# Will this change to a Trainium2 kernel pass its check?

The kernel runs 3 model parts in a row (fastc, vitl, phimoe) on the 8 cores of one Trainium2 chip. It is written with Tile and Bass and kept as a source tree under src/, which a build step joins into one file. The check builds it, runs it in the instruction-level simulator with the race detector on, and compares the outputs with a reference. The source before the change passes.

## The change

~~~diff
--- a/src/fastc/conv.py
+++ b/src/fastc/conv.py
@@ -1,10 +1,9 @@
 from src.common.consts import add_row
-from src.common.engines import section
+from src.common.engines import Banks, section
 from src.common.names import ACT, ALU
 from src.common.norms import Turner, in_turn
 from src.common.warm import keep_warm, stay_warm
 from src.fastc.config import EPS, GROUPS, HALO, ROWS, TAPS, WINDOW
-from src.fastc.ffn import add_bias
 def project(m, f, done, key, w, hT, order):
     nc, pe, dve, made = m.nc, m.pe, m.dve, []
     for g in range(GROUPS):
@@ -25,28 +24,30 @@
     for g in range(GROUPS if key == "b_pw2" else 0):
         done.at(out[g], f.norm.xn[g])
     return out
-def gated(m, f, g, hT):
+def gated(m, f, hT):
     nc, pe, act, dve = m.nc, m.pe, m.act, m.dve
-    (rows, at), first = f.row("b_pw1"), f.late.at["b_pw1"]
-    for bank, half in ((g, 1), (2 + g, 0)):
-        for t in range(4):
-            ps, c = m.arena.bank(bank)[:, t * ROWS : (t + 1) * ROWS], 512 * half + 128 * t
-            for n, k in enumerate(in_turn(4, g == 0)):
-                pe.wait(hT[k])
-                nc.tensor.matmul(ps, lhsT=f.pw1[:, k, c : c + 128], rhs=f.hT[:, g, k, :], start=n == 0, stop=False)
-            last = add_bias(m, ps, f.late.rows, first + 4 * half + t, ROWS)
-        ready = pe.did(last)
-        src = m.arena.bank(bank)[:, 0 : 4 * ROWS].rearrange("p (k t) -> p k t", t=ROWS)
-        if half:
-            act.wait(ready)
-            gate = act.did(nc.scalar.activation(out=f.gate[:, g, :, :], in_=src, func=ACT.Tanh, scale=0.5))
-        else:
-            dve.wait(ready, gate)
-            c = HALO + g * ROWS
-            made = dve.did(nc.vector.scalar_tensor_tensor(f.u[:, :, c : c + ROWS], f.gate[:, g, :, :], 1.0, src, ALU.add, ALU.mult))
+    gates, values, (rows, at) = Banks(m, (0, 1)), Banks(m, (2, 3)), f.row("b_pw1")
+    for t in range(4):
+        b = [gates.take(), values.take()]
+        ps = [m.arena.bank(i)[:, 0:WINDOW] for i in b]
+        nc.tensor.matmul(ps[1], lhsT=rows[:, t * 128 : t * 128 + 128], rhs=m.const.pick[:, at, 0:WINDOW], start=True, stop=False)
+        for j, c in ((0, 512 + t * 128), (1, t * 128)):
+            out = ps[j].rearrange("p (g t) -> p g t", g=GROUPS)
+            for n, k in enumerate(in_turn(4)):
+                pe.wait(hT[0][k], hT[1][k])
+                last = nc.tensor.matmul(out, lhsT=f.pw1[:, k, c : c + 128], rhs=f.hT[:, :, k, :], start=j == 0 and n == 0, stop=n == 3)
+            ready = pe.did(last)
+            if j == 0:
+                act.wait(ready)
+                gate = act.did(nc.scalar.activation(out=f.gate[:, t, :], in_=ps[0], func=ACT.Tanh, scale=0.5, bias=f.gate_bias(t)))
+                gates.give(b[0], gate)
+        dve.wait(ready, gate)
+        made = dve.did(nc.vector.scalar_tensor_tensor(f.u[:, t, HALO : HALO + WINDOW], f.gate[:, t, :], 1.0, ps[1], ALU.add, ALU.mult))
+        values.give(b[1], made)
     dve.wait(made)
-    c = WINDOW if g else HALO
-    return dve.did(nc.vector.tensor_scalar(f.u[:, :, c : c + HALO], f.u[:, :, c : c + HALO], f.mask[:, g : g + 1], None, ALU.mult))
+    for side, c in ((0, HALO), (1, WINDOW)):
+        made = dve.did(nc.vector.tensor_scalar(f.u[:, :, c : c + HALO], f.u[:, :, c : c + HALO], f.mask[:, side : side + 1], None, ALU.mult))
+    return made
 def conv(m, f):
     nc, pe, act, dve, pool, s = m.nc, m.pe, m.act, m.dve, m.pool, f.norm
     xn_block = lambda g: lambda k: s.xn[g][0:ROWS, 128 * k : 128 * k + 128]
@@ -60,12 +61,13 @@
         xn = project(m, f, done, "b_o", f.wo, turned_mix, in_turn(4))
         done.at(pe.now(), f.wo)
         keep_warm(m, 7)
+        hT = []
         for g in range(GROUPS):
             turner.flip(xn_block(g), 4, xn[g])
-            hT = turner.scaled(f.hT[:, g, :, :], 4, lambda k: f.cols("g_c", k), lambda k: f.cols("b_c", k), alone=g == 0)
-            made = gates = gated(m, f, g, hT)
-        tanh = act.now()
-        done.at(tanh, f.gate)
+            keep_warm(m, 3 if g else 6)
+            hT.append(turner.scaled(f.hT[:, g, :, :], 4, lambda k: f.cols("g_c", k), lambda k: f.cols("b_c", k), alone=g == 0))
+        made = gates = gated(m, f, hT)
+        done.at(act.now(), f.gate, m.arena.pairs[0])
         keep_warm(m, 2)
         pe.wait(made, zero)
         conved = []
@@ -80,15 +82,16 @@
         keep_warm(m, 4)
         def turned_dw(g):
             turner.flip(xn_block(g), 4, xn[g])
+            keep_warm(m, 2, 3)
             return turner.scaled(f.hT[:, g, :, :], 4, lambda k: f.cols("g_dw", k), lambda k: f.cols("b_dw", k), ACT.Silu)
         done.at(pe.now(), f.u)
-        done.at(gates, f.gate, f.u)
+        done.at(gates, f.gate, f.u, m.arena.pairs[1])
         pe.wait(xn[1])
         project(m, f, done, "b_pw2", f.pw2, turned_dw, range(4))
         done.at(pe.now(), f.hT)
         stay_warm(m, 7)
-        done.pe = [f.mix_got, m.const.ident, m.const.pick, f.rows, f.late.rows, f.pw1, f.diag, f.pw2, *m.arena.pairs[0:3]]
-        done.act = [f.late.cols, m.arena.pairs[0]]
-        done.dve = [f.x, *s.own(), *s.xn, f.late.cols, f.mask, m.arena.pairs[1]]
+        done.pe = [f.mix_got, m.const.ident, m.const.pick, f.rows, f.pw1, f.diag, f.pw2, *m.arena.pairs[0:3]]
+        done.act = [f.late.cols]
+        done.dve = [f.x, *s.own(), *s.xn, f.late.cols, f.mask]
         done.pool = [s.rstd, s.mv, m.const.half, f.u]
 
--- a/src/fastc/ffn.py
+++ b/src/fastc/ffn.py
@@ -2,55 +2,50 @@
 from src.common.engines import Banks, section
 from src.common.names import ACT, ALU
 from src.common.norms import Turner, in_turn
-from src.common.warm import stay_warm
+from src.common.warm import keep_warm
 from src.fastc.config import GROUPS, HIDDEN, ROWS
-TILES = 6
 def add_bias(m, out, rows, r, n):
     return m.nc.tensor.matmul(out, lhsT=rows[:, :], rhs=m.const.ident[:, r : r + 1].to_broadcast([128, n]), start=False, stop=True)
-def up_group(m, f, g, up, columns, key, hT, banks):
+def up_tiles(m, f, up, tag, hT, banks):
     nc, pe, act, ticks = m.nc, m.pe, m.act, []
-    for first in range(0, 16, TILES):
-        b, n = banks.take(), min(TILES, 16 - first)
-        for t in range(first, first + n):
-            ps = m.arena.bank(b)[:, (t - first) * ROWS : (t - first + 1) * ROWS]
-            for i, k in enumerate(in_turn(4, g == 0)):
-                pe.wait(hT[k])
-                nc.tensor.matmul(ps, lhsT=up[:, k, t * 128 : (t + 1) * 128], rhs=f.hT[:, g, k, :], start=i == 0, stop=False)
-            last = add_bias(m, ps, columns.rows, columns.at[key] + t, ROWS)
+    for t in range(16):
+        b = banks.take()
+        ps = m.arena.bank(b)[:, 0 : GROUPS * ROWS].rearrange("p (g t) -> p g t", g=GROUPS)
+        for i, k in enumerate(in_turn(4)):
+            pe.wait(hT[0][k], hT[1][k])
+            last = nc.tensor.matmul(ps, lhsT=up[:, k, t * 128 : (t + 1) * 128], rhs=f.hT[:, :, k, :], start=i == 0, stop=i == 3)
         act.wait(pe.did(last))
-        src, out = m.arena.bank(b)[:, 0 : n * ROWS], f.hid[:, g, first : first + n, :].rearrange("p k t -> p (k t)")
-        t = act.did(nc.scalar.activation(out=out, in_=src, func=ACT.Silu))
-        banks.give(b, t)
-        ticks += [t] * n
+        ticks.append(act.did(nc.scalar.activation(out=f.hid[:, :, t, :], in_=ps, func=ACT.Silu, bias=f.cols(f"b_{tag}up", t))))
+        banks.give(b, ticks[t])
     return ticks
-def ffn(m, f, x, tag, up, down, meanwhile, tail, now=(0, 1)):
+def ffn(m, f, x, tag, up, down, meanwhile, tail, warm, now=(0, 1)):
     nc, pe, act, s = m.nc, m.pe, m.act, f.norm
     rows, columns = 16 // len(down), f.early if tag == "f1" else f.late
     row, at = f.row("b_" + tag + "down")
     with section(m, "ffn_" + tag) as done:
         meanwhile.before()
-        turner, banks, hid = Turner(m, done, f.hT, ROWS), Banks(m, (0, 1, 2, 3)), []
+        turner, hT = Turner(m, done, f.hT, ROWS), []
         for g in range(GROUPS):
             turner.flip(lambda k: s.xn[g][0:ROWS, 128 * k : 128 * k + 128], 4)
             done.at(pe.now(), s.xn[g])
-            hT = turner.scaled(f.hT[:, g, :, :], 4, lambda k: f.cols("g_" + tag, k), lambda k: f.cols("b_" + tag, k), alone=g == 0)
-            if g == 0:
-                meanwhile.emit()
-            hid.append(up_group(m, f, g, up, columns, f"b_{tag}up", hT, banks))
-        meanwhile.later(hid[1][0])
+            keep_warm(m, 3 if g else warm, 3)
+            hT.append(turner.scaled(f.hT[:, g, :, :], 4, lambda k: f.cols("g_" + tag, k), lambda k: f.cols("b_" + tag, k), alone=g == 0))
+        meanwhile.emit()
+        hid = up_tiles(m, f, up, tag, hT, Banks(m, (0, 1, 2, 3)))
+        meanwhile.later(hid[1])
         done.at(pe.now(), f.hT, m.arena.pairs[0], m.arena.pairs[1])
         done.at(act.now(), m.arena.pairs[0], m.arena.pairs[1])
         for g in range(GROUPS):
             ps = m.arena.bank(4 + g)[0:ROWS, :]
             add_row(m, ps, row, at, ROWS)
             for k in range(16):
-                pe.wait(hid[g][k])
+                pe.wait(hid[k])
                 last = nc.tensor.matmul(ps, lhsT=f.hid[:, g, k, :], rhs=down[k // rows][:, k % rows, :], start=False, stop=k == 15)
             made = pe.did(last)
             if g in now:
                 join(m, f, done, x, g, made, tail)
         meanwhile.end()
-        done.pe += [up, *down, f.rows, columns.rows, m.const.ident, m.const.pick, f.hid, m.arena.pairs[2]]
+        done.pe += [up, *down, f.rows, m.const.ident, m.const.pick, f.hid, m.arena.pairs[2]]
         done.act += [columns.cols, f.hid]
         done.dve += [f.x, *s.own(), columns.cols]
         done.pool += [s.rstd, s.mv, m.const.half]
--- a/src/fastc/qkv.py
+++ b/src/fastc/qkv.py
@@ -3,6 +3,7 @@
 from src.common.exchange import swap
 from src.common.names import ACT, ALU
 from src.common.norms import Turner, in_turn
+from src.common.warm import keep_warm
 from src.fastc.config import GROUPS, HALO, OWN, OWN_ROWS, ROWS
 from src.fastc.ffn import add_bias
 HALF = OWN // 2
@@ -36,12 +37,13 @@
             sent[g, i] = dve.did(nc.vector.tensor_tensor(out, by_head(f.straight[:, i, :]), by_head(f.turned[:, i, :]), ALU.add))
         for g in range(GROUPS):
             turner.flip(lambda k: s.xn[g][0:ROWS, 128 * k : 128 * k + 128], 4)
+            keep_warm(m, 2 if g else 5, 4)
             hT = turner.scaled(f.hT[:, g, :, :], 4, lambda k: f.cols("g_a", k), lambda k: f.cols("b_a", k), alone=g == 0)
             project(g, 0, hT)
             project(g, 1, hT)
             rotate(g, 0)
             rotate(g, 1)
-        done.pe = [*s.xn, f.late.rows, m.const.ident, f.hT, f.wqk, f.rot, f.raw, *m.arena.pairs[0:2]]
+        done.pe = [*s.xn, f.late.rows, m.const.ident, m.const.pick, f.hT, f.wqk, f.rot, f.raw, *m.arena.pairs[0:3]]
         done.act = [f.raw, f.late.cols, m.arena.pairs[0]]
         done.dve = [f.late.cols, f.trigT, f.raw, f.straight, f.turned, f.qk, m.arena.pairs[1]]
 def values(m, f):
--- a/src/fastc/start.py
+++ b/src/fastc/start.py
@@ -90,7 +90,9 @@
             act.did(nc.scalar.copy(out=f.wqk[:, :, :, c, :], in_=w[:, :, :].rearrange("p k (h c) -> p k h c", c=64)))
     def end(self):
         m, f, nc, pe, act = self.m, self.f, self.m.nc, self.m.pe, self.m.act
-        f.late.turn(m, 0, line=act)
+        act.wait(f.late.turn(m, 0, line=act))
+        c = f.late.at["b_pw1"] + 4
+        act.did(nc.scalar.mul(f.late.cols[:, c : c + 4], f.late.cols[:, c : c + 4], 0.5))
         pe.wait(self.trig)
         for j in range(2):
             ps = m.arena.bank16(1)[:, j * OWN : (j + 1) * OWN]
--- a/src/fastc/state.py
+++ b/src/fastc/state.py
@@ -42,7 +42,7 @@
         self.rinv = at("fc_rinv", [ROWS, 4], F32, S + 28128)
         self.mix_send = at("fc_mix_send", [ROWS, 8, GROUPS, 64], BF16, MIX)
         self.mix_got = at("fc_mix_got", [ROWS, GROUPS, 512], BF16, MIX + 2048)
-        self.gate = at("fc_gate", [128, GROUPS, 4, ROWS], F32, S)
+        self.gate = at("fc_gate", [128, 4, WINDOW], F32, S)
         self.u = at("fc_u", [128, 4, 224], BF16, S + 2688)
         self.y0 = [at(f"fc_y0{j}", [ROWS, 512], BF16, S + 8192 + 1024 * j) for j in range(2)]
         self.cT = [at(f"fc_cT{j}", [128, 4, 80], BF16, MIX + 2112 + 640 * j) for j in range(2)]
@@ -58,6 +58,8 @@
     def qk_bias(self, h):
         c = self.late.n - 8 + h
         return self.late.cols[:, c : c + 1]
+    def gate_bias(self, t):
+        return self.cols("b_pw1", 4 + t)
     def row_in(self, key):
         p, c = self.row_at[key]
         return self.rows[p : p + 1, c, :]
--- a/src/schedule.py
+++ b/src/schedule.py
@@ -22,7 +22,7 @@
 from src.vitl.state import Vitl
 def fastc(m, f, v, h, stream):
     start(m, f, stream)
-    ffn(m, f, f.xin, "f1", f.f1up, f.f1down, Meanwhile(m, f), then_norm(m, f, EPS))
+    ffn(m, f, f.xin, "f1", f.f1up, f.f1down, Meanwhile(m, f), then_norm(m, f, EPS), 3)
     with opened(m, [f.qT[0:64, :], f.kT[0:64, :]], 2) as cc:
         queries_keys(m, f)
         cc.send(*to_heads(f))
@@ -38,7 +38,7 @@
     with opened(m, [c[:, :, :, :] for c in v.c_all], 2) as cc:
         conv(m, f)
         stream.start(10, 11)
-        ffn(m, f, f.x, "f2", f.f2up, f.f2down, Fold(m, v), then_out(m, f), now=(0,))
+        ffn(m, f, f.x, "f2", f.f2up, f.f2down, Fold(m, v), then_out(m, f), 9, now=(0,))
         turn_out(m, f, 0)
         cc.send(to_next(f, v, 0))
         second_group(m, f)
~~~

## Review

The diff rewrites gated in src/fastc/conv.py so that both groups share one matmul and the banks come from Banks, and it moves pairs between the done lists. From the hunks of that file: which waits, banks and tiles surround gated before the change, and which lines read f.gate and f.u afterwards?

~~~text
$ cat -n src/fastc/conv.py | sed -n '1,80p'
1	from src.common.consts import add_row
2	from src.common.engines import section
3	from src.common.names import ACT, ALU
4	from src.common.norms import Turner, in_turn
5	from src.common.warm import keep_warm, stay_warm
6	from src.fastc.config import EPS, GROUPS, HALO, ROWS, TAPS, WINDOW
7	from src.fastc.ffn import add_bias
8	def project(m, f, done, key, w, hT, order):
9	    nc, pe, dve, made = m.nc, m.pe, m.dve, []
10	    for g in range(GROUPS):
11	        add_row(m, m.arena.bank(4 + g)[0:ROWS, :], *f.row(key), ROWS)
12	    for g in range(GROUPS):
13	        ps, ticks = m.arena.bank(4 + g)[0:ROWS, :], hT(g)
14	        for n, k in enumerate(order):
15	            pe.wait(ticks[k])
16	            last = nc.tensor.matmul(ps, lhsT=f.hT[:, g, k, :], rhs=w[:, k, :], start=False, stop=n == 3)
17	        made.append(pe.did(last))
18	    def add(g):
19	        dve.wait(made[g])
20	        t = dve.did(nc.vector.tensor_tensor(f.x[:, g, :], m.arena.bank(4 + g)[0:ROWS, :], f.x[:, g, :], ALU.add))
21	        if key == "b_pw2":
22	            done.at(t, m.arena.pairs[2])
23	        return f.x[:, g, :], t
24	    out = f.norm.norm_both(m, [lambda: add(0), lambda: add(1)], EPS)
25	    for g in range(GROUPS if key == "b_pw2" else 0):
26	        done.at(out[g], f.norm.xn[g])
27	    return out
28	def gated(m, f, g, hT):
29	    nc, pe, act, dve = m.nc, m.pe, m.act, m.dve
30	    (rows, at), first = f.row("b_pw1"), f.late.at["b_pw1"]
31	    for bank, half in ((g, 1), (2 + g, 0)):
32	        for t in range(4):
33	            ps, c = m.arena.bank(bank)[:, t * ROWS : (t + 1) * ROWS], 512 * half + 128 * t
34	            for n, k in enumerate(in_turn(4, g == 0)):
35	                pe.wait(hT[k])
36	                nc.tensor.matmul(ps, lhsT=f.pw1[:, k, c : c + 128], rhs=f.hT[:, g, k, :], start=n == 0, stop=False)
37	            last = add_bias(m, ps, f.late.rows, first + 4 * half + t, ROWS)
38	        ready = pe.did(last)
39	        src = m.arena.bank(bank)[:, 0 : 4 * ROWS].rearrange("p (k t) -> p k t", t=ROWS)
40	        if half:
41	            act.wait(ready)
42	            gate = act.did(nc.scalar.activation(out=f.gate[:, g, :, :], in_=src, func=ACT.Tanh, scale=0.5))
43	        else:
44	            dve.wait(ready, gate)
45	            c = HALO + g * ROWS
46	            made = dve.did(nc.vector.scalar_tensor_tensor(f.u[:, :, c : c + ROWS], f.gate[:, g, :, :], 1.0, src, ALU.add, ALU.mult))
47	    dve.wait(made)
48	    c = WINDOW if g else HALO
49	    return dve.did(nc.vector.tensor_scalar(f.u[:, :, c : c + HALO], f.u[:, :, c : c + HALO], f.mask[:, g : g + 1], None, ALU.mult))
50	def conv(m, f):
51	    nc, pe, act, dve, pool, s = m.nc, m.pe, m.act, m.dve, m.pool, f.norm
52	    xn_block = lambda g: lambda k: s.xn[g][0:ROWS, 128 * k : 128 * k + 128]
53	    with section(m, "conv") as done:
54	        turner = Turner(m, done, f.hT, ROWS)
55	        for c in (slice(0, HALO), slice(HALO + WINDOW, 224)):
56	            zero = pool.did(nc.gpsimd.memset(f.u[:, :, c], 0.0))
57	        def turned_mix(g):
58	            turner.flip(lambda k: f.mix_got[:, g, 128 * k : 128 * k + 128], 4)
59	            return turner.plain(f.hT[:, g, :, :], 4)
60	        xn = project(m, f, done, "b_o", f.wo, turned_mix, in_turn(4))
61	        done.at(pe.now(), f.wo)
62	        keep_warm(m, 7)
63	        for g in range(GROUPS):
64	            turner.flip(xn_block(g), 4, xn[g])
65	            hT = turner.scaled(f.hT[:, g, :, :], 4, lambda k: f.cols("g_c", k), lambda k: f.cols("b_c", k), alone=g == 0)
66	            made = gates = gated(m, f, g, hT)
67	        tanh = act.now()
68	        done.at(tanh, f.gate)
69	        keep_warm(m, 2)
70	        pe.wait(made, zero)
71	        conved = []
72	        for g in range(GROUPS):
73	            for t in range(4):
74	                ps = m.arena.bank(4 + g)[:, t * 128 : t * 128 + 128]
75	                for j in range(TAPS):
76	                    c = g * ROWS + j
77	                    last = nc.tensor.matmul(ps, lhsT=f.u[:, t, c : c + 128], rhs=f.diag[:, t, j, :], start=j == 0, stop=j == TAPS - 1)
78	            conved.append((m.arena.bank(4 + g)[0:ROWS, :], pe.did(last)))
79	        xn = s.norm_both(m, [lambda: conved[0], lambda: conved[1]], EPS)
80	        keep_warm(m, 4)
~~~

The lines show gated with fixed banks g and 2 + g, add_bias closing each accumulation, and conv's matmul readers of f.u behind pe.wait(made, zero); they show no later reader of f.gate. From the diff's import of Banks from src/common/engines.py: what do take and give wait on, and what does section do with the done lists?

~~~text
$ cat -n src/common/engines.py | sed -n '1,80p'
1	from contextlib import contextmanager
2	class Line:
3	    def __init__(self, sem, engine):
4	        self.engine, self.sem, self.n, self.seen = engine, sem, 0, {}
5	    def did(self, ins):
6	        ins.then_inc(self.sem, 1)
7	        self.n += 1
8	        return self, self.n
9	    def wait(self, *ticks):
10	        for tick in ticks:
11	            if tick is None:
12	                continue
13	            line, n = tick
14	            if self.seen.get(line, 0) < n:
15	                self.engine.wait_ge(line.sem, n)
16	                self.seen[line] = n
17	    def now(self):
18	        return self, self.n
19	class Done:
20	    def __init__(self):
21	        self.pe, self.act, self.dve, self.pool, self.more = [], [], [], [], {}
22	    def at(self, tick, *tensors):
23	        line, n = tick
24	        self.more.setdefault((line.sem, n), []).extend(tensors)
25	@contextmanager
26	def section(m, name):
27	    lines = {"pe": m.pe, "act": m.act, "dve": m.dve, "pool": m.pool}
28	    for line in lines.values():
29	        line.n, line.seen = 0, {}
30	    done, table = Done(), {}
31	    with m.tc.tile_critical(name=name, done=table):
32	        yield done
33	        for key, line in lines.items():
34	            tensors = getattr(done, key)
35	            assert line.n > 0 or not tensors, (name, key)
36	            if line.n:
37	                table.setdefault((line.sem, line.n), []).extend(whole(t) for t in tensors)
38	        for key, tensors in done.more.items():
39	            table.setdefault(key, []).extend(whole(t) for t in tensors)
40	def whole(t):
41	    return t[(slice(None),) * len(t.shape)]
42	class Banks:
43	    def __init__(self, m, banks):
44	        self.m, self.banks, self.turn, self.free = m, banks, 0, {}
45	    def take(self):
46	        b = self.banks[self.turn % len(self.banks)]
47	        self.turn += 1
48	        self.m.pe.wait(self.free.get(b))
49	        return b
50	    def give(self, b, tick):
51	        self.free[b] = tick
~~~

take waits on PE for the tick that give stored, and section resets every line's count and builds the release table from final counts and from the ticks given to done.at. The diff adds keep_warm calls, some with a third argument, in conv.py, ffn.py and qkv.py. From their import of src/common/warm.py: which bank does keep_warm write, and does it increment anything or wait on anything?

~~~text
$ cat -n src/common/warm.py | sed -n '1,40p'
1	def idle_matmul(m, out):
2	    pick = m.const.pick[:, :, :].rearrange("p j c -> p (j c)")
3	    return m.nc.tensor.matmul(out, lhsT=m.const.ident[:, :], rhs=pick[:, 0:512], start=True, stop=True)
4	def stay_warm(m, n, free=None):
5	    m.pe.wait(free)
6	    keep_warm(m, n - 1)
7	    m.pe.did(idle_matmul(m, m.arena.bank(0)))
8	def keep_warm(m, n, bank=0):
9	    for _ in range(n):
10	        idle_matmul(m, m.arena.bank(bank))
~~~

keep_warm writes columns 0:512 of one bank, bank 0 by default, with start=True and neither a wait nor an increment. Whether each new target bank is free depends on the other writers and readers. From the arena.bank calls seen: which lines in the whole of src/ name arena banks, pairs, Banks, keep_warm or stay_warm?

~~~text
$ grep -rnE '(fastc|common|schedule).*(arena|bank16\(|Banks\(|keep_warm\(|stay_warm\()' src
src/common/machine.py:3:from src.common.arena import Arena
src/build.py:3:The modules import each other as usual, by full path: "from src.common.arena import place", "from src.common import arena".
~~~

The pattern matched inside line text, so those lines did not show the bank users. The Turner named in conv.py line 54 is imported from src/common/norms.py, and a flip comes ahead of each keep_warm call that the diff adds in conv.py, ffn.py and qkv.py. Which bank do flip, scaled and plain use, and which waits do they hold on PE, ACT and DVE?

~~~text
$ cat -n src/common/norms.py | sed -n '1,80p'
1	from src.common.names import ACT, ALU, BF16, F32
2	class Norm:
3	    def __init__(self, m, name, rows, groups, width, offset, first=0):
4	        self.rows, self.groups, self.width, self.p = rows, groups, width, slice(first, first + rows)
5	        self.parts = max(1, width // 512)
6	        at = m.arena.at
7	        self.stats = at(name + "_stats", [128, groups, self.parts, 6], F32, offset)
8	        offset += (groups * self.parts * 24 + 31) // 32 * 32
9	        self.mv = at(name + "_mv", [128, groups, 2], F32, offset)
10	        self.rstd = at(name + "_rstd", [128, groups], F32, offset + 32)
11	        self.xn = [at(f"{name}_xn{g}", [128, width], BF16, offset + 64 + 2 * width * g) for g in range(groups)]
12	    def clear(self, m):
13	        return m.pool.did(m.nc.gpsimd.memset(self.mv[:, :, :], 1.0))
14	    def part(self, m, g, c, x, ready):
15	        m.dve.wait(ready)
16	        self.last = m.dve.did(m.nc.vector.bn_stats(out=self.stats[self.p, g, c, :], in_=x))
17	    def measure(self, m, g, eps):
18	        nc, dve, pool, p = m.nc, m.dve, m.pool, self.p
19	        dve.wait(self.last)
20	        dve.wait(dve.did(nc.vector.bn_aggr(out=self.mv[p, g, :], in_=self.stats[p, g, :, :])))
21	        pool.wait(dve.did(nc.vector.tensor_scalar(self.mv[p, g, 1:2], self.mv[p, g, 1:2], eps, None, ALU.add)))
22	        return pool.did(nc.gpsimd.tensor_tensor(self.rstd[:, g : g + 1], self.mv[:, g, 1:2], m.const.half[:, 0:1], ALU.pow))
23	    def rows_of(self, g):
24	        return self.mv[self.p, g, 0:1], self.rstd[self.p, g : g + 1]
25	    def apply(self, m, g, x, eps, root=None):
26	        m.dve.wait(root or self.measure(m, g, eps))
27	        return m.dve.did(m.nc.vector.tensor_scalar(self.xn[g][self.p, :], x, *self.rows_of(g), ALU.subtract, ALU.mult))
28	    def norm(self, m, g, x, eps, ready):
29	        self.part(m, g, 0, x, ready)
30	        return self.apply(m, g, x, eps)
31	    def norm_both(self, m, made, eps):
32	        x0, t = made[0]()
33	        self.part(m, 0, 0, x0, t)
34	        root = self.measure(m, 0, eps)
35	        x1, t1 = made[1]()
36	        first = self.apply(m, 0, x0, eps, root)
37	        self.part(m, 1, 0, x1, t1)
38	        return [first, self.apply(m, 1, x1, eps)]
39	    def own(self):
40	        return [self.stats, self.mv, self.rstd]
41	def in_turn(tiles, alone=False):
42	    half = tiles // 2
43	    return list(range(tiles)) if alone else [k for j in range(half) for k in (half + j, j)]
44	class Turner:
45	    def __init__(self, m, done, home, rows, p=None):
46	        self.m, self.done, self.home, self.rows, self.p, self.free = m, done, home, rows, p or slice(0, rows), [None, None]
47	    def flip(self, src, tiles, xn=None):
48	        m, half, ticks = self.m, tiles // 2, []
49	        for i in range(2):
50	            m.pe.wait(xn, self.free[i])
51	            for j in range(half):
52	                to = m.arena.bank16(6 + i)[:, j * self.rows : (j + 1) * self.rows]
53	                t = m.nc.tensor.transpose(to, src(i * half + j), m.const.ident[self.p, self.p])
54	            ticks.append(m.pe.did(t))
55	        self.flipped = ticks
56	        return ticks
57	    def _bank(self, i, half):
58	        return self.m.arena.bank16(6 + i)[:, 0 : half * self.rows].rearrange("p (k t) -> p k t", t=self.rows)
59	    def plain(self, out, tiles, cols=None):
60	        m, half, ticks, cols = self.m, tiles // 2, [], cols or slice(0, self.rows)
61	        for i, line in enumerate((m.act, m.dve)):
62	            line.wait(self.flipped[i])
63	            src, dst = self._bank(i, half)[:, :, cols], out[:, i * half : (i + 1) * half, :]
64	            self.free[i] = line.did(m.nc.scalar.copy(out=dst, in_=src) if i == 0 else m.nc.vector.tensor_copy(out=dst, in_=src))
65	            ticks += [self.free[i]] * half
66	            self.done.at(self.free[i], m.arena.pairs[3], self.home)
67	        return ticks
68	    def scaled(self, out, tiles, gain, bias, func=ACT.Identity, alone=False):
69	        m, half, ticks = self.m, tiles // 2, []
70	        for i in range(2):
71	            by_act = i == 0 or alone or func != ACT.Identity
72	            line = m.act if by_act else m.dve
73	            line.wait(self.flipped[i])
74	            for j in range(half):
75	                k, src = i * half + j, self._bank(i, half)[:, j, :]
76	                if by_act:
77	                    t = m.nc.scalar.activation(out=out[:, k, :], in_=src, func=func, scale=gain(k), bias=bias(k))
78	                else:
79	                    t = m.nc.vector.tensor_scalar(out[:, k, :], src, gain(k), bias(k), ALU.mult, ALU.add)
80	                ticks.append(line.did(t))
~~~

Turner uses banks 6 and 7 with waits on its own free ticks, so keep_warm in banks 0, 3 and 4 does not touch it. Open hazards: conv.py line 69 may overwrite bank 0 under the Tanh of t=2; f.gate beside f.u; the bounds of const.pick at WINDOW; column biases b_f1up, b_f2up, b_pw1; bank 3 in ffn. From the state.py hunk: where are gate, u and cols placed?

~~~text
$ cat -n src/fastc/state.py | sed -n '1,80p'
1	from src.common.columns import Columns
2	from src.common.names import BF16, F32
3	from src.common.norms import Norm
4	from src.fastc.config import BCAST, BROW, COLS, DIAG, GROUPS, HALO, HT, MASK, MIX, NORM, OWN, ROWS, S, TAPS, TRIG, WINDOW, X
5	KEYS_EARLY = ["g_f1", "b_f1", "b_f1up"]
6	KEYS = ["g_a", "b_a", "g_c", "b_c", "b_pw1", "g_dw", "b_dw", "g_f2", "b_f2", "b_f2up"]
7	ROW_KEYS = ["b_f1down", "b_v", "b_o", "b_pw1", "b_pw2", "b_f2down"]
8	class Fastc:
9	    def __init__(self, m, stream):
10	        at, i = m.arena.at, m.ins
11	        v = lambda k: i["fastc_" + k]
12	        self.early = Columns(m, "fc_early", [(k, v(k)) for k in KEYS_EARLY], COLS)
13	        self.late = Columns(m, "fc", [(k, v(k)) for k in KEYS], COLS + 384, spare=8)
14	        self.taps = Columns(m, "fc_taps", [("taps", v("taps").rearrange("j f -> (j f)"))], COLS + 1024)
15	        self.rows = at("fc_rows", [128, 2, 512], BF16, BROW)
16	        self.row_at = {k: (32 * (j % 4), j // 4) for j, k in enumerate(ROW_KEYS)}
17	        self.bc = {k: at("fc_bc_" + k, [ROWS, 512], BF16, BCAST + 1024 * j) for j, k in enumerate(["g_out", "b_out"])}
18	        self.x = at("fc_x", [ROWS, GROUPS, 512], F32, X)
19	        self.norm = Norm(m, "fc_n", ROWS, GROUPS, 512, NORM)
20	        self.hT = at("fc_hT", [128, GROUPS, 4, ROWS], BF16, HT)
21	        self.diag = at("fc_diag", [128, 4, TAPS, 128], BF16, DIAG)
22	        self.angles = at("fc_angles", [80, 2, 2, 32], BF16, BCAST + 3072)
23	        self.trig = at("fc_trig", [80, 2, 2, 4, 32], BF16, BCAST + 2048)
24	        self.trigT = at("fc_trigT", [128, 2, OWN], BF16, TRIG)
25	        self.rot = at("fc_rot", [128, 128], BF16, TRIG + 640)
26	        self.mask = at("fc_mask", [128, 2], F32, MASK)
27	        self.xin = at("fc_xin", [ROWS, GROUPS, 512], BF16, S)
28	        self.hid = at("fc_hid", [128, GROUPS, 16, ROWS], BF16, S + 2048)
29	        self.raw = at("fc_raw", [128, 2, 320], BF16, S)
30	        self.straight = at("fc_straight", [128, 2, 2 * OWN], BF16, S + 2560)
31	        self.turned = at("fc_turned", [128, 2, 2 * OWN], BF16, S + 3840)
32	        self.wqk = at("fc_wqk", [128, 4, 8, 2, 64], BF16, S + 8192)
33	        self.qk = at("fc_qk", [128, 8, OWN], BF16, S + 16384)
34	        self.v = [at(f"fc_v{j}", [80, 8, 64], BF16, S + 18944 + 1024 * j) for j in range(2)]
35	        self.qT = at("fc_qT", [128, HALO + 1280 + HALO], BF16, S + 20992)
36	        self.kT = at("fc_kT", [128, 1280], BF16, S + 23584)
37	        self.V = at("fc_V", [128, 10, 66], BF16, S + 26144)
38	        self.rest = at("fc_rest", [128, 2, 128], BF16, S + 27488)
39	        self.PT = [at(f"fc_PT{j}", [128, 10 * WINDOW + 48], BF16, S + 3456 * j) for j in range(2)]
40	        self.part = at("fc_part", [128, 10, 2], F32, S + 28000)
41	        self.top = at("fc_top", [128, 10], BF16, S + 28096)
42	        self.rinv = at("fc_rinv", [ROWS, 4], F32, S + 28128)
43	        self.mix_send = at("fc_mix_send", [ROWS, 8, GROUPS, 64], BF16, MIX)
44	        self.mix_got = at("fc_mix_got", [ROWS, GROUPS, 512], BF16, MIX + 2048)
45	        self.gate = at("fc_gate", [128, GROUPS, 4, ROWS], F32, S)
46	        self.u = at("fc_u", [128, 4, 224], BF16, S + 2688)
47	        self.y0 = [at(f"fc_y0{j}", [ROWS, 512], BF16, S + 8192 + 1024 * j) for j in range(2)]
48	        self.cT = [at(f"fc_cT{j}", [128, 4, 80], BF16, MIX + 2112 + 640 * j) for j in range(2)]
49	        add = stream.add
50	        self.f1up = add("f1up", 0, 0, v("w_f1up"))
51	        self.f1down = [add(f"f1down{j}", 1, 4096 * j, v("w_f1down")[512 * j : 512 * j + 512, :]) for j in range(4)]
52	        self.wq, self.wk, self.wv, self.wo = (add("fc_w" + c, 2, 4096 * j, v("w_" + c)) for j, c in enumerate("qkvo"))
53	        self.pw1, self.pw2 = add("pw1", 3, 0, v("w_pw1")), add("pw2", 3, 8192, v("w_pw2"))
54	        self.f2up = add("f2up", 4, 0, v("w_f2up"))
55	        self.f2down = [add("f2down", 5, 0, v("w_f2down"))]
56	    def cols(self, key, k=0):
57	        return (self.early if key in KEYS_EARLY else self.late)(key, k)
58	    def qk_bias(self, h):
59	        c = self.late.n - 8 + h
60	        return self.late.cols[:, c : c + 1]
61	    def row_in(self, key):
62	        p, c = self.row_at[key]
63	        return self.rows[p : p + 1, c, :]
64	    def row(self, key):
65	        p, c = self.row_at[key]
66	        return self.rows[:, c, :], p // 32
~~~

Turner holds banks 6 and 7 only in the lines read. add_row is imported in conv.py line 1 from src/common/consts.py, and m.const.pick decides whether pick at 0:WINDOW is in bounds and one-hot for the new bias matmul. What shape and contents has pick, and which line of add_row sets start?

~~~text
$ cat -n src/common/consts.py | sed -n '1,70p'
1	from src.common.names import ALU, BF16, F32
2	WIDE = 168
3	class Consts:
4	    def __init__(self, m, offset):
5	        at = m.arena.at
6	        self.ident = at("ident", [128, 128], BF16, offset)
7	        self.minus = at("minus", [128, 128], BF16, offset + 256)
8	        self.pick = at("pick", [128, 4, WIDE], BF16, offset + 512)
9	        self.half = at("half", [128, 8], F32, offset + 512 + 8 * WIDE)
10	    def make(self, m):
11	        g, pool = m.nc.gpsimd, m.pool
12	        pool.wait(pool.did(g.memset(self.ident[:, :], 0.0)))
13	        first = pool.did(g.affine_select(out=self.ident[:, :], in_=self.ident[:, :], compare_op=ALU.not_equal, fill=1.0, base=0,
14	                                         pattern=[[-1, 128]], channel_multiplier=1))
15	        pool.did(g.memset(self.half[:, :], -0.5))
16	        pool.wait(pool.did(g.memset(self.pick[:, :, :], 0.0)))
17	        pool.did(g.affine_select(out=self.pick[:, :, :], in_=self.pick[:, :, :], compare_op=ALU.not_equal, fill=1.0, base=0,
18	                                 pattern=[[-32, 4], [0, WIDE]], channel_multiplier=1))
19	        pool.wait(first)
20	        pool.did(g.tensor_scalar(self.minus[:, :], self.ident[:, :], -1.0, None, ALU.mult))
21	    def all(self):
22	        return [self.ident, self.minus, self.pick, self.half]
23	def add_row(m, out, rows, j, n, first=True, last=False):
24	    return m.nc.tensor.matmul(out, lhsT=m.const.pick[:, j, 0:n], rhs=rows, start=first, stop=last)
~~~

pick is 168 columns wide and one-hot per 32-partition block; b_pw1 is row key 3, so its bias row sits at partition 96; gate at S must end by u at S + 2688. The new bias uses need the row's contents and the column turning, both prepared in src/fastc/start.py, which the diff edits. What loads the rows, and which columns does end turn?

~~~text
$ cat -n src/fastc/start.py | sed -n '14,93p'
14	    f.taps.load(m, done, nc.scalar)
15	    table = nc.inline_tensor(m.np.array([[r > 0, r < 7] for r in range(8)], dtype="float32"), name="fc_edges")
16	    q.dma_start(out=f.mask[:, :], in_=table[m.ds(pid, 1), :].to_broadcast([128, 2])).then_inc(edge, 16)
17	    done.more.update({(in_x, 64): [f.xin], (edge, 16): [f.mask]})
18	def load_rest(m, f, done, stream):
19	    q, i = m.nc.sync, m.ins
20	    in_rows, in_angles = (m.tc.alloc_semaphore("in_" + k) for k in ("rows", "angles"))
21	    stream.emit(done, 0, 1)
22	    for k in f.row_at:
23	        m.nc.scalar.dma_start(out=f.row_in(k), in_=i["fastc_" + k][0:512].unsqueeze(0)).then_inc(in_rows, 16)
24	    r = f.late.n - 8
25	    f.late.load(m, done, q, [(f.late.rows[r : r + 8, 64 * c : 64 * c + 64], i["fastc_b_" + k].rearrange("(h e) -> h e", e=64)) for c, k in enumerate("qk")])
26	    for j, k in enumerate(("fastc_cos", "fastc_sin")):
27	        q.dma_start(out=f.angles[:, j, :, :], in_=i[k].rearrange("(g p) n -> p g n", p=80)).then_inc(in_angles, 16)
28	    stream.emit(done, 2, 3)
29	    done.more.update({(in_rows, 16 * len(f.row_at)): [f.rows], (in_angles, 32): [f.angles]})
30	def load_small(m, f, v, h):
31	    with section(m, "load_small") as done:
32	        hold(m, (f.mix_got,))
33	        in_out, q = m.tc.alloc_semaphore("in_out_rows"), m.nc.sync
34	        for k, t in f.bc.items():
35	            q.dma_start(out=t[:, :], in_=m.ins["fastc_" + k].unsqueeze(0).to_broadcast([ROWS, 512])).then_inc(in_out, 16)
36	        done.more[(in_out, 32)] = [*f.bc.values(), f.mix_got]
37	        v.load(m, done)
38	        h.load(m, done)
39	def start(m, f, stream):
40	    nc, pe, act, pool = m.nc, m.pe, m.act, m.pool
41	    with section(m, "zeros") as done:
42	        for t in (f.early.rows[:, :], f.late.rows[:, :], f.rows[:, :, :]):
43	            m.dve.did(nc.vector.memset(t, 0.0))
44	        done.at((m.dve, 1), f.early.rows)
45	        done.dve = [f.rows, f.late.rows]
46	    with section(m, "first_loads") as done:
47	        load_first(m, f, done)
48	        load_rest(m, f, done, stream)
49	    with section(m, "constants") as done:
50	        f.norm.clear(m)
51	        m.const.make(m)
52	        done.pool = [*m.const.all(), f.norm.mv]
53	    with section(m, "first_norm") as done:
54	        keep_warm(m, 11)
55	        pe.did(nc.tensor.matmul(m.arena.bank(0)[:, 0:128], lhsT=m.const.ident[:, :], rhs=m.const.ident[:, :], start=True, stop=True))
56	        act.did(nc.scalar.activation(out=f.rinv[:, 0:1], in_=m.const.half[0:ROWS, 0:1], func=ACT.Silu))
57	        for g, t in enumerate(f.norm.norm_both(m, [lambda g=g: (f.xin[:, g, :], None) for g in range(GROUPS)], EPS)):
58	            done.at(t, f.norm.xn[g])
59	        done.pe = [m.const.ident, m.const.pick, m.arena.pairs[0]]
60	        done.act = [m.const.half, f.rinv]
61	        done.dve = [f.xin, *f.norm.own()]
62	        done.pool = [m.const.half, f.norm.mv, f.norm.rstd]
63	class Meanwhile:
64	    def __init__(self, m, f):
65	        self.m, self.f = m, f
66	    def before(self):
67	        m, f = self.m, self.f
68	        ticks = [c.turn(m, bank, scaled) for c, bank, scaled in ((f.early, 5, ()), (f.taps, 4, (("taps", 0, 36, 0.5),)))]
69	        m.act.wait(ticks[0])
70	        m.dve.wait(ticks[1])
71	    def emit(self):
72	        m, f, nc, dve = self.m, self.f, self.m.nc, self.m.dve
73	        for k in range(4):
74	            for j in range(TAPS):
75	                dve.did(nc.vector.tensor_scalar(f.diag[:, k, j, :], m.const.ident[:, :], f.taps("taps", 4 * j + k), None, ALU.mult))
76	        zero = [dve.did(nc.vector.memset(t, 0.0)) for t in (f.rot[:, :], f.qT[:, :], f.kT[:, :])][-1]
77	        dve.wait(zero)
78	        dve.did(nc.vector.memset(f.kT[64:65, :], 1.0))
79	        dve.did(nc.vector.memset(f.V[:, :, 64:65], 1.0))
80	        for a in (0, 64):
81	            dve.did(nc.vector.tensor_copy(out=f.rot[a : a + 32, a + 32 : a + 64], in_=m.const.ident[a : a + 32, a : a + 32]))
82	            dve.did(nc.vector.tensor_copy(out=f.rot[a + 32 : a + 64, a : a + 32], in_=m.const.minus[a + 32 : a + 64, a + 32 : a + 64]))
83	        self.made = dve.now()
84	    def later(self, tick):
85	        m, f, nc, act = self.m, self.f, self.m.nc, self.m.act
86	        for j in range(2):
87	            for g in range(2):
88	                self.trig = act.did(nc.scalar.copy(out=f.trig[:, j, g, :, :], in_=f.angles[:, j, g, :].unsqueeze(1).to_broadcast([80, 4, 32])))
89	        for c, w in enumerate((f.wq, f.wk)):
90	            act.did(nc.scalar.copy(out=f.wqk[:, :, :, c, :], in_=w[:, :, :].rearrange("p k (h c) -> p k h c", c=64)))
91	    def end(self):
92	        m, f, nc, pe, act = self.m, self.f, self.m.nc, self.m.pe, self.m.act
93	        f.late.turn(m, 0, line=act)
~~~

Each bias row loads its first 512 values into a zeroed f.rows, so partition 96 holds the value half of b_pw1. In conv.py line 69, keep_warm stands after t=3 of the new loop, where PE has waited for the Tanh ticks of t=0 and t=1 but not for that of t=2, and before pe.wait(made, zero). Which ordering does the race detector demand for accesses by two engines?

~~~text
$ grep -rnE '[Rr]ace detect|detect_race|race_det|vector clock|happens.before|tile_critical' docs
(library or docs, not printed)
~~~

The docs grep pointed, in docs/trainium-docs/memories/02-psum.md at line 206, to the rule that unordered accesses of two engines to one PSUM bank and quadrant are reported even without shared bytes, so Tanh and keep_warm in bank 0 count. From the diff's banks and Fold: where are WINDOW and ROWS set, who else uses a bank, and where are Fold and Columns.turn?

~~~text
$ grep -rnE '^(WINDOW|ROWS|GROUPS|HALO|S|COLS|OWN|ROWS, .*|GROUPS, .*) *[,=]|class Fold|def turn\(|def before|def later|bank\([0-3a-z]+\)|Banks\(' src
src/vitl/config.py:3:OWN = 128
src/vitl/config.py:6:COLS, SMALL = 208896, 209920
src/vitl/mlp.py:47:        banks, hid = Banks(m, (0, 1, 2, 3)), []
src/vitl/mlp.py:50:            ps = m.arena.bank(b)[:, 0:128]
src/vitl/fold.py:3:class Fold:
src/vitl/fold.py:6:    def before(self):
src/vitl/fold.py:17:    def later(self, tick):
src/vitl/fold.py:37:    ps = m.arena.bank(2)
src/vitl/fold.py:44:    ps = m.arena.bank(3)[0:1, 0:128]
src/vitl/enter.py:29:    emit([m.arena.bank(part)[:, 0:480], m.arena.bank(2 + part)[:, 0:480]], 2, 6, 0, lambda t: blocks(t, part))
src/vitl/enter.py:47:        banks = Banks(m, (6, 7))
src/vitl/enter.py:52:                ps, first = m.arena.bank(b)[:, 128 * t : 128 * t + 128], 128 * (2 * pair + t)
src/vitl/enter.py:58:            src = m.arena.bank(b)[:, 0:256].rearrange("p (a c) -> p a c", c=64)
src/common/warm.py:7:    m.pe.did(idle_matmul(m, m.arena.bank(0)))
src/common/warm.py:10:        idle_matmul(m, m.arena.bank(bank))
src/common/arena.py:19:        return self.bank(i).bitcast(BF16)
src/common/columns.py:19:    def turn(self, m, bank, scaled=(), line=None):
src/common/attention.py:9:        self.ring, self.norm = Banks(m, (4, 5, 6)), None
src/common/attention.py:34:        ps = self.m.arena.bank(b)[64:65, 0 : 128 * len(tops)]
src/common/attention.py:44:        ps = self.m.arena.bank(b)
src/phimoe/config.py:1:ROWS, WIDTH = 32, 2048
src/phimoe/config.py:2:OWN = 16
src/phimoe/config.py:6:COLS, IDENT32, MASK = 210496, 210944, 211456
src/phimoe/leave.py:13:        ps = m.arena.bank(0)[rows, 0:256]
src/phimoe/attend.py:11:    by_key = m.arena.bank(3)[:, 0:128].rearrange("p (t h b) -> p t h b", t=2, b=OWN)
src/phimoe/qkv.py:22:    ps = m.arena.bank(0)[:, 0 : 5 * OWN]
src/phimoe/qkv.py:29:    pv = m.arena.bank(1)[0:OWN, 0:128]
src/phimoe/qkv.py:34:    ps = m.arena.bank(2)[:, 0 : 5 * OWN]
src/fastc/config.py:2:OWN, HALO = 160, 4
src/fastc/config.py:3:ROWS, GROUPS = 84, 2
src/fastc/config.py:4:WINDOW = ROWS * GROUPS
src/fastc/config.py:8:COLS, BROW, BCAST, X, MIX, NORM, HT, DIAG, TRIG, MASK, S = 2048, 4096, 6144, 9856, 13952, 18048, 20224, 21568, 30784, 32704, 32768
src/fastc/start.py:55:        pe.did(nc.tensor.matmul(m.arena.bank(0)[:, 0:128], lhsT=m.const.ident[:, :], rhs=m.const.ident[:, :], start=True, stop=True))
src/fastc/start.py:66:    def before(self):
src/fastc/start.py:84:    def later(self, tick):
src/fastc/conv.py:33:            ps, c = m.arena.bank(bank)[:, t * ROWS : (t + 1) * ROWS], 512 * half + 128 * t
src/fastc/conv.py:39:        src = m.arena.bank(bank)[:, 0 : 4 * ROWS].rearrange("p (k t) -> p k t", t=ROWS)
src/fastc/ffn.py:15:            ps = m.arena.bank(b)[:, (t - first) * ROWS : (t - first + 1) * ROWS]
src/fastc/ffn.py:21:        src, out = m.arena.bank(b)[:, 0 : n * ROWS], f.hid[:, g, first : first + n, :].rearrange("p k t -> p (k t)")
src/fastc/ffn.py:32:        turner, banks, hid = Turner(m, done, f.hT, ROWS), Banks(m, (0, 1, 2, 3)), []
(42 lines in all)
~~~

src/fastc/config.py lines 3-4 give ROWS 84 and GROUPS 2, so WINDOW is 168: equal to WIDE, and gate fills 4 x 168 x 4 = 2688 bytes, ending where u starts. The grep located Fold, which schedule.py hands to ffn, in src/vitl/fold.py, a file that also names banks 2 and 3. Are those banks used in before, ahead of the new keep_warm in bank 3, and who reads them?

~~~text
$ cat -n src/vitl/fold.py | sed -n '1,60p'
1	from src.common.engines import section
2	from src.common.names import ALU
3	class Fold:
4	    def __init__(self, m, v):
5	        self.m, self.v = m, v
6	    def before(self):
7	        self.cols = self.v.cols.turn(self.m, 5, line=self.m.act)
8	    def emit(self):
9	        m, v, nc, dve, c = self.m, self.v, self.m.nc, self.m.dve, self.v.cols
10	        t = self.cols
11	        for k in range(4):
12	            dve.wait(t)
13	            dve.wait(dve.did(nc.vector.tensor_scalar(v.low[:, :], v.raw[:, k, :], c("g_a", k), None, ALU.mult)))
14	            t = dve.did(nc.vector.scalar_tensor_tensor(v.folded[:, k, :], v.raw[:, 4 + k, :], c("g_a", 4 + k), v.low[:, :], ALU.mult, ALU.add))
15	        a = c.at["b_a"]
16	        dve.did(nc.vector.tensor_copy(out=v.ba16[:, :], in_=c.cols[:, a : a + 8]))
17	    def later(self, tick):
18	        v, nc, dve = self.v, self.m.nc, self.m.dve
19	        zero = [dve.did(nc.vector.memset(t, 0.0)) for t in (v.bv2[:, :], v.b_o[:, :], v.qT[:, :, :], v.kT[:, :, :])][-1]
20	        dve.wait(zero)
21	        dve.did(nc.vector.memset(v.kT[64:65, :, :], 1.0))
22	        dve.did(nc.vector.memset(v.V[:, :, :, 64:65], 1.0))
23	    def end(self):
24	        pass
25	    def last(self, done):
26	        v = self.v
27	        done.pe += [v.cols.rows]
28	        done.act += [v.cols.cols, self.m.arena.pairs[2]]
29	        done.dve += [v.low, v.raw, v.folded, v.cols.cols, v.ba16, v.qT, v.kT, v.V, v.bv2, v.b_o]
30	def fold_bias_now(m, v):
31	    with section(m, "fold_bias") as done:
32	        fold_bias(m, v)
33	        done.pe = [v.raw, v.ba16, v.bv, m.const.pick, m.arena.pairs[1]]
34	        done.dve = [v.bias, v.bv2, v.cols.cols, m.arena.pairs[1]]
35	def fold_bias(m, v):
36	    nc, pe, dve, c = m.nc, m.pe, m.dve, v.cols
37	    ps = m.arena.bank(2)
38	    for j in range(2):
39	        for k in range(8):
40	            t = nc.tensor.matmul(ps[:, j : j + 1], lhsT=v.raw[:, k, 128 * j : 128 * j + 128], rhs=v.ba16[:, k : k + 1], start=k == 0, stop=k == 7)
41	    dve.wait(pe.did(t))
42	    a = c.at["b_q"]
43	    dve.did(nc.vector.tensor_tensor(v.bias[:, :], ps[:, 0:2], c.cols[:, a : a + 2], ALU.add))
44	    ps = m.arena.bank(3)[0:1, 0:128]
45	    for k in range(8):
46	        nc.tensor.matmul(ps, lhsT=v.ba16[:, k : k + 1], rhs=v.raw[:, k, 256:384], start=k == 0, stop=False)
47	    dve.wait(pe.did(nc.tensor.matmul(ps, lhsT=m.const.pick[0:1, 0, 0:1], rhs=v.bv[:, :], start=False, stop=True)))
48	    dve.did(nc.vector.tensor_copy(out=v.bv2[0:1, :], in_=ps))
~~~

Fold.before uses bank 5 through turn, and its later takes no wait on its tick; banks 2 and 3 belong to fold_bias in another section, so keep_warm in bank 3 stands clear of Fold. The earlier grep located Columns.turn at line 19 of src/common/columns.py. Does turn fill b_pw1, b_f1up and b_f2up columns, and does it return a tick that act.wait accepts?

~~~text
$ cat -n src/common/columns.py | sed -n '1,45p'
1	from src.common.names import BF16, F32
2	class Columns:
3	    def __init__(self, m, name, vectors, offset, spare=0):
4	        self.at, rows = {}, 0
5	        for key, v in vectors:
6	            self.at[key] = rows
7	            rows += v.shape[0] // 128
8	        rows += spare
9	        assert rows <= 128
10	        self.name, self.vectors, self.n = name, vectors, rows
11	        self.rows = m.arena.at(name + "_rows", [128, 128], BF16, offset)
12	        self.cols = m.arena.at(name + "_cols", [128, rows], F32, offset + 256)
13	    def load(self, m, done, queue, more=()):
14	        moves = [(self.rows[self.at[k] : self.at[k] + v.shape[0] // 128, :], v.rearrange("(k p) -> k p", p=128)) for k, v in self.vectors]
15	        sem = m.tc.alloc_semaphore("in_" + self.name)
16	        for out, src in [*moves, *more]:
17	            queue.dma_start(out=out, in_=src).then_inc(sem, 16)
18	        done.more[(sem, 16 * (len(moves) + len(more)))] = [self.rows]
19	    def turn(self, m, bank, scaled=(), line=None):
20	        out = m.arena.bank16(bank)[:, 0 : self.n]
21	        t = m.pe.did(m.nc.tensor.transpose(out, self.rows[0 : self.n, :], m.const.ident[0 : self.n, 0 : self.n]))
22	        if line is m.act:
23	            m.act.wait(t)
24	            return m.act.did(m.nc.scalar.copy(out=self.cols[:, :], in_=out))
25	        m.dve.wait(t)
26	        t = m.dve.did(m.nc.vector.tensor_copy(out=self.cols[:, :], in_=out))
27	        for key, k, n, factor in scaled:
28	            m.dve.wait(t)
29	            c = self.cols[:, self.at[key] + k : self.at[key] + k + n]
30	            t = m.dve.did(m.nc.vector.tensor_scalar(c, c, factor, None, m.alu.mult))
31	        return t
32	    def __call__(self, key, k=0):
33	        c = self.at[key] + k
34	        return self.cols[:, c : c + 1]
~~~

turn copies all of a Columns object's columns and returns its last ACT or DVE tick, so act.wait accepts it and b_pw1, b_f1up and b_f2up are filled. What remains is bank 0 at conv.py line 69, where no PE wait for the Tanh of t=2 was found. Does the check report that overwrite as a data race?

## Verdict

1. The change runs gated once over both groups, with gates in banks 0, 1 and values in banks 2, 3.
2. Before, gated's group 0 Tanh read bank 0, and PE then waited for later ACT ticks (hT of group 1) before keep_warm(m, 2), conv.py line 69, overwrote bank 0.
3. Now t=0 and t=2 use bank 0, t=1 and t=3 bank 1. Banks.take (engines.py 45-49) makes PE at t=3 wait for the Tanh of t=1 and the made of t=1. The hT ticks are older. Nothing before keep_warm makes PE wait for the Tanh of t=2.
4. keep_warm (warm.py 8-10) has no wait and writes bank 0; pe.wait(made, zero), line 70, comes after it. ACT's read of bank 0 at t=2 and this PE write are unordered. The done lists do not order this Tanh and this PE write inside the section. 02-psum.md line 206 says such pairs are reported. This weighs most and should fire.
5. Closed: gate is 4 x 168 x 4 = 2688 bytes and ends at u; pick's WIDE is 168 = WINDOW; start.py line 23 loads the value half of b_pw1 and line 43 zeroes the rest; Columns.turn fills the columns and returns a tick; Turner uses banks 6, 7; Meanwhile.before uses banks 4, 5 and Fold.before bank 5, so bank 3 is clear in ffn.
6. Open, weighed lower: bank 4 in qkv.py (its body was not read) and the release of early.rows, dropped from ffn's done.pe.

Forecast: data race.

## The check

~~~text
tile_stack_fastc_vitl_phimoe.py: 35 modules, 1507 lines
E   concourse.bass_interp.WorkerRaceCondition: Worker process crashed during simulation: 1 (exit code 1), 2 (exit code 1), 3 (exit code 1), 4 (exit code 1), 5 (exit code 1), 6 (exit code 1), 7 (exit code 1), 8 (exit code 1)
E   Worker 1 raised bass_rust.PsumBankConflict: PSUM bank conflict (core 0): PE WRITE(banks01) and the earlier Activation READ(banks01) both use PSUM bank 0, partitions 0-31, and nothing orders them: the earlier instruction is Activation instruction #109 and engine PE is only synchronized with Activation instructions through #108. Two engines may not access one 2048-byte PSUM bank within the same 32-partition quadrant at the same time, reads included and whether or not their bytes overlap (here partitions 0-127 on Activation and 0-127 on PE): the bank is one single-ported RAM per partition and the hardware does not arbitrate. On trn2 the NEFF runs to completion and NRT reports TRAINIUM_NC_ERROR_TYPE_PSUM_COLLISION (NRT_EXEC_COMPLETED_WITH_ERR, code 1004), a colliding read can return corrupted data and a colliding Activation or DVE write is mostly dropped; measured for every pairing of a PE write, an Activation read or write and a DVE read or write in one block, clean across quadrants and across banks. Order the two with a semaphore wait, or put them on different banks. (neuron-cc's s
E   Prior Instruction I-1619 : ACT Activation wait:S[did_pe]>=133 out=[dt.float32@timed_kernel/fc_gate_144_set+336:[[672, 128], [1, 168]]] in=[dt.float32@banks01_set:[[1024, 128], [1, 168]], dt.float32@timed_kernel/fc_cols_105_set+22:[[64, 128], [1, 1]], 0.5, 0] func=ActivationFunctionType.Tanh  update:S[did_act]++1 layer=timed_kernel
E   Current Instruction I-1646 :  PE Matmult out=[dt.float32@banks01_set:[[1024, 128], [1, 512]]] in=[dt.bfloat16@timed_kernel/pick_96_set:[[672, 128], [1, 512]], dt.bfloat16@timed_kernel/ident_94_set:[[128, 128], [1, 128]]] start_tensor_calc=True stop_tensor_calc=True tile_size=(128, 128) tile_position=(0, 0)  layer=timed_kernel
E   Prior READ AP: PhysicalAccessPattern(ap=[[1024, 128], [1, 168]], offset=0, dtype=dt.float32, dynamic_ap_info=None, memref='banks01', memsetref='banks01_set', shape_register=None, bass_ap=None)
E   Current WRITE AP: PhysicalAccessPattern(ap=[[1024, 128], [1, 512]], offset=0, dtype=dt.float32, dynamic_ap_info=None, memref='banks01', memsetref='banks01_set', shape_register=None, bass_ap=None)
E   Prior Instruction Traceback:
E     File "test_sim_stack_fastc_vitl_phimoe.py", line 1161, in test_tile_stack_fastc_vitl_phimoe
E       _rtest()
E     File "test_sim_stack_fastc_vitl_phimoe.py", line 867, in test_tile_stack_fastc_vitl_phimoe
E       _ret = tile_stack_fastc_vitl_phimoe_kernel(tc, ins, outs)
E     File "src/main.py:12, in tile_stack_fastc_vitl_phimoe_kernel
E       schedule__run(common_machine__Machine(tc, ins, outs))
E     File "src/schedule.py:81, in schedule__run
E       schedule__fastc(m, f, v, h, stream)
E     File "src/schedule.py:39, in schedule__fastc
E       fastc_conv__conv(m, f)
E     File "src/fastc/conv.py:69, in fastc_conv__conv
E       made = gates = fastc_conv__gated(m, f, hT)
E     File "src/fastc/conv.py:42, in fastc_conv__gated
E       gate = act.did(nc.scalar.activation(out=f.gate[:, t, :], in_=ps[0], func=common_names__ACT.Tanh, scale=0.5, bias=f.gate_bias(t)))
E   Current Instruction Traceback:
E     File "test_sim_stack_fastc_vitl_phimoe.py", line 1161, in test_tile_stack_fastc_vitl_phimoe
E       _rtest()
E     File "test_sim_stack_fastc_vitl_phimoe.py", line 867, in test_tile_stack_fastc_vitl_phimoe
E       _ret = tile_stack_fastc_vitl_phimoe_kernel(tc, ins, outs)
E     File "src/main.py:12, in tile_stack_fastc_vitl_phimoe_kernel
E       schedule__run(common_machine__Machine(tc, ins, outs))
E     File "src/schedule.py:81, in schedule__run
E       schedule__fastc(m, f, v, h, stream)
E     File "src/schedule.py:39, in schedule__fastc
E       fastc_conv__conv(m, f)
E     File "src/fastc/conv.py:71, in fastc_conv__conv
E       common_warm__keep_warm(m, 2)
E     File "src/common/warm.py:10, in common_warm__keep_warm
E       common_warm__idle_matmul(m, m.arena.bank(bank))
E     File "src/common/warm.py:3, in common_warm__idle_matmul
E       return m.nc.tensor.matmul(out, lhsT=m.const.ident[:, :], rhs=pick[:, 0:512], start=True, stop=True)
E   (The other workers' errors are in this exception's `raised`, and on stderr.)
1 failed
~~~

## Finding the cause

The run reported the forecast race: PE's keep_warm write against ACT's Tanh read in bank 0, PE being synchronized with ACT through #108 where #109 is needed. Bank 4 is a candidate target at conv.py line 71, since conv's own matmuls start there in PE order. Which PE waits and bank 4 readers stand between project and that line in the changed file?

~~~text
$ cat -n src/fastc/conv.py | sed -n '7,84p'
7	def project(m, f, done, key, w, hT, order):
8	    nc, pe, dve, made = m.nc, m.pe, m.dve, []
9	    for g in range(GROUPS):
10	        add_row(m, m.arena.bank(4 + g)[0:ROWS, :], *f.row(key), ROWS)
11	    for g in range(GROUPS):
12	        ps, ticks = m.arena.bank(4 + g)[0:ROWS, :], hT(g)
13	        for n, k in enumerate(order):
14	            pe.wait(ticks[k])
15	            last = nc.tensor.matmul(ps, lhsT=f.hT[:, g, k, :], rhs=w[:, k, :], start=False, stop=n == 3)
16	        made.append(pe.did(last))
17	    def add(g):
18	        dve.wait(made[g])
19	        t = dve.did(nc.vector.tensor_tensor(f.x[:, g, :], m.arena.bank(4 + g)[0:ROWS, :], f.x[:, g, :], ALU.add))
20	        if key == "b_pw2":
21	            done.at(t, m.arena.pairs[2])
22	        return f.x[:, g, :], t
23	    out = f.norm.norm_both(m, [lambda: add(0), lambda: add(1)], EPS)
24	    for g in range(GROUPS if key == "b_pw2" else 0):
25	        done.at(out[g], f.norm.xn[g])
26	    return out
27	def gated(m, f, hT):
28	    nc, pe, act, dve = m.nc, m.pe, m.act, m.dve
29	    gates, values, (rows, at) = Banks(m, (0, 1)), Banks(m, (2, 3)), f.row("b_pw1")
30	    for t in range(4):
31	        b = [gates.take(), values.take()]
32	        ps = [m.arena.bank(i)[:, 0:WINDOW] for i in b]
33	        nc.tensor.matmul(ps[1], lhsT=rows[:, t * 128 : t * 128 + 128], rhs=m.const.pick[:, at, 0:WINDOW], start=True, stop=False)
34	        for j, c in ((0, 512 + t * 128), (1, t * 128)):
35	            out = ps[j].rearrange("p (g t) -> p g t", g=GROUPS)
36	            for n, k in enumerate(in_turn(4)):
37	                pe.wait(hT[0][k], hT[1][k])
38	                last = nc.tensor.matmul(out, lhsT=f.pw1[:, k, c : c + 128], rhs=f.hT[:, :, k, :], start=j == 0 and n == 0, stop=n == 3)
39	            ready = pe.did(last)
40	            if j == 0:
41	                act.wait(ready)
42	                gate = act.did(nc.scalar.activation(out=f.gate[:, t, :], in_=ps[0], func=ACT.Tanh, scale=0.5, bias=f.gate_bias(t)))
43	                gates.give(b[0], gate)
44	        dve.wait(ready, gate)
45	        made = dve.did(nc.vector.scalar_tensor_tensor(f.u[:, t, HALO : HALO + WINDOW], f.gate[:, t, :], 1.0, ps[1], ALU.add, ALU.mult))
46	        values.give(b[1], made)
47	    dve.wait(made)
48	    for side, c in ((0, HALO), (1, WINDOW)):
49	        made = dve.did(nc.vector.tensor_scalar(f.u[:, :, c : c + HALO], f.u[:, :, c : c + HALO], f.mask[:, side : side + 1], None, ALU.mult))
50	    return made
51	def conv(m, f):
52	    nc, pe, act, dve, pool, s = m.nc, m.pe, m.act, m.dve, m.pool, f.norm
53	    xn_block = lambda g: lambda k: s.xn[g][0:ROWS, 128 * k : 128 * k + 128]
54	    with section(m, "conv") as done:
55	        turner = Turner(m, done, f.hT, ROWS)
56	        for c in (slice(0, HALO), slice(HALO + WINDOW, 224)):
57	            zero = pool.did(nc.gpsimd.memset(f.u[:, :, c], 0.0))
58	        def turned_mix(g):
59	            turner.flip(lambda k: f.mix_got[:, g, 128 * k : 128 * k + 128], 4)
60	            return turner.plain(f.hT[:, g, :, :], 4)
61	        xn = project(m, f, done, "b_o", f.wo, turned_mix, in_turn(4))
62	        done.at(pe.now(), f.wo)
63	        keep_warm(m, 7)
64	        hT = []
65	        for g in range(GROUPS):
66	            turner.flip(xn_block(g), 4, xn[g])
67	            keep_warm(m, 3 if g else 6)
68	            hT.append(turner.scaled(f.hT[:, g, :, :], 4, lambda k: f.cols("g_c", k), lambda k: f.cols("b_c", k), alone=g == 0))
69	        made = gates = gated(m, f, hT)
70	        done.at(act.now(), f.gate, m.arena.pairs[0])
71	        keep_warm(m, 2)
72	        pe.wait(made, zero)
73	        conved = []
74	        for g in range(GROUPS):
75	            for t in range(4):
76	                ps = m.arena.bank(4 + g)[:, t * 128 : t * 128 + 128]
77	                for j in range(TAPS):
78	                    c = g * ROWS + j
79	                    last = nc.tensor.matmul(ps, lhsT=f.u[:, t, c : c + 128], rhs=f.diag[:, t, j, :], start=j == 0, stop=j == TAPS - 1)
80	            conved.append((m.arena.bank(4 + g)[0:ROWS, :], pe.did(last)))
81	        xn = s.norm_both(m, [lambda: conved[0], lambda: conved[1]], EPS)
82	        keep_warm(m, 4)
83	        def turned_dw(g):
84	            turner.flip(xn_block(g), 4, xn[g])
~~~

The read shows that PE waits for xn[0] and xn[1] at conv.py line 66, and both come after the two DVE adds that read banks 4 and 5, so bank 4 is quiet on all other engines at line 71. Does the kernel pass with those two idle matmuls sent to bank 4?

PsumBankConflict names bank 0: the PE idle matmul of keep_warm(m, 2), conv.py line 71, against ACT's Tanh, line 42, instruction #109, with PE synchronized through #108. The Tanh's output offset 336 is 2 x 168, so t is 2. Two gate banks alternate: t=2 uses bank 0 and t=3 uses bank 1. At t=3, take waits only for the tick of t=1, and the hT ticks that PE waits for are older than gated. Then line 71 writes bank 0 without a wait, ahead of pe.wait(made, zero) at line 72. In the source before the change, PE had waited for hT of group 1, whose ACT ticks follow group 0's Tanh in bank 0. The merged gated with Banks(m, (0, 1)) lost that order. Bank 4 has no pending reader there, and conv's matmuls follow in it on PE.

~~~diff
--- a/src/fastc/conv.py
+++ b/src/fastc/conv.py
@@ -68,7 +68,7 @@
             hT.append(turner.scaled(f.hT[:, g, :, :], 4, lambda k: f.cols("g_c", k), lambda k: f.cols("b_c", k), alone=g == 0))
         made = gates = gated(m, f, hT)
         done.at(act.now(), f.gate, m.arena.pairs[0])
-        keep_warm(m, 2)
+        keep_warm(m, 2, 4)
         pe.wait(made, zero)
         conved = []
         for g in range(GROUPS):
~~~

The conflict on bank 0 should go away: the idle matmuls write bank 4 after PE has waited for the adds that read it, and conv's matmuls restart that bank in PE order. The kernel will likely pass; the risk left is an accuracy or race fault after conv that this stop hid.

~~~text
tile_stack_fastc_vitl_phimoe.py: 35 modules, 1507 lines
Relative error of output 0 in the simulator: 3.694e-03
Relative error of output 1 in the simulator: 4.542e-03
Relative error of output 2 in the simulator: 5.460e-03
1 passed
~~~

## Why

In src/fastc/conv.py the merged gated alternates its gate banks 0 and 1. At t=3, Banks.take makes PE wait for the Tanh of t=1, and no PE wait before the following keep_warm(m, 2) covers the Tanh of t=2, which reads bank 0. That keep_warm writes bank 0 with no wait of its own, ahead of pe.wait(made, zero). The check stopped with PsumBankConflict on bank 0: PE was synchronized through Activation #108, and the read was #109. With those idle matmuls sent to bank 4 and nothing else altered, the check passed.

At this keep_warm, bank 0 failed while PE had not waited for its last Tanh; bank 0 before the change and bank 4 in the passing version held, PE having already waited for a tick at or after the last read by another engine.

Read before the verdict: src/fastc/conv.py:1-80, src/common/engines.py:1-80, src/common/warm.py:1-40, src/common/norms.py:1-80, src/fastc/state.py:1-80, src/common/consts.py:1-70, src/fastc/start.py:14-93, src/vitl/fold.py:1-60, src/common/columns.py:1-45.
